# Will this change to a Trainium2 kernel pass its check?

The kernel runs 3 model parts in a row (gemma, jetmoe, whisper) on the 8 cores of one Trainium2 chip. It is written with Tile and Bass and kept as a source tree under src/, which a build step joins into one file. The check builds it, runs it in the instruction-level simulator with the race detector on, and compares the outputs with a reference. The source before the change passes.

## The change

~~~diff
--- a/src/common/plan.py
+++ b/src/common/plan.py
@@ -116,7 +116,7 @@
         "gathered": (1, 2, 3, 4, 5, 7),
         "dense": (1, 2, 3, 6),
         "cut": ({"vector": 0, "scalar": 1}, {"vector": 2, "scalar": 3}, {"vector": 4}, {"scalar": 5}),
-        "turned": ((6, 7), (6, 7), (6, 7), (6, 7)),
+        "turned": ((6, 7), (0, 1), (6, 7), (6, 7)),
         "sums": ({"vector": 0, "scalar": 1}, {"vector": 2, "scalar": 3}, {"vector": 2}, {"scalar": 3}),
     },
     "whisper": {
--- a/src/gemma/loads.py
+++ b/src/gemma/loads.py
@@ -42,8 +42,7 @@
     k.map.free(f"w{g}")
     for name in ("w_gate", "w_up"):
         k.w_all[name, g] = k.map.tile(f"w{g}", f"{name}{g}", [P, 16, 384])
-    loads = [main_rows(k, name, g, 4) for name in ("w_gate", "w_up")]
-    k.stream.section(f"gemma_gate_up{g}", loads, after=after, window=[(0, 4)])
+    k.stream.section(f"gemma_gate_up{g}", [main_rows(k, name, g, 8) for name in ("w_gate", "w_up")], after=after)
 def load_down(k, region, count, old=None):
     k.map.free(old or region)
     rows = k.ins["w_down"].rearrange("(n i p) c -> n p i c", p=P, i=2)
--- a/src/gemma/oproj.py
+++ b/src/gemma/oproj.py
@@ -14,9 +14,8 @@
     nc = k.nc
     y = k.map.bank("y", [P, COLS], turn=t)
     pairs = [(k.mixT[t][:, i // 2, i % 2, :], k.wo[:, i, :]) for i in range(16)]
-    yield from accumulate_in_steps(nc, y[:], pairs, (7, 15))
+    yield from accumulate_in_steps(nc, y[:], pairs, (7,))
     square_sum(nc, y[:], k.mine[t][:, 0:1], k.junk[:], ROOT_D)
-    yield
     nc.vector.tensor_tensor(out=k.yg[t][:], in0=y[:], in1=k.g_a2[:], op=ALU.mult)
 def scale(k, t, n):
     i, ones = 2 * "yxz".index(n), k.const.ones[landed_rows(t), 0:1]
@@ -24,7 +23,6 @@
 def residual(k, t):
     r = scale(k, t, "y")
     scaled_sum(k.nc, k.x1[:, t, :], k.yg[t][:], r, k.xs[:, t, :])
-    yield
     square_sum(k.nc, k.x1[:, t, :], k.mine[t][:, 1:2], k.junk[:], ROOT_D)
 def mlp_input(k, t):
     nc, x1 = k.nc, k.x1[:, t, :]
--- a/src/gemma/order_attention.py
+++ b/src/gemma/order_attention.py
@@ -80,33 +80,30 @@
     run(k.a3, 1)
     run(a2)
 def output(k):
-    o0, o1, o2, k.o3 = (output_projection(k, t) for t in range(NT))
-    r0, r1, *k.residuals = (residual(k, t) for t in range(NT))
+    o0, o1, o2, o3 = (output_projection(k, t) for t in range(NT))
     run(o0, 1)
     run(k.a3, 1)
-    run(o0, 2)
+    run(o0)
     run(k.a3)
+    run(o1, 1)
     share(k, 0, "y")
-    run(o0)
-    run(o1, 3)
+    run(o1)
+    run(o2, 1)
+    share(k, 1, "y")
+    k.warm(5, 5)
+    residual(k, 0)
+    run(o2)
+    mlp_input(k, 0)
     k.warm(3, 5)
-    share(k, 1, "y")
-    run(o1)
-    run(r0, 1)
-    run(o2, 1)
-    mlp_input(k, 0)
-    run(r0)
-    run(o2, 2)
-    k.warm(2, 5)
+    residual(k, 1)
+    k.warm(5, 5)
     share(k, 2, "y")
-    run(r1, 1)
-    run(o2)
-    run(k.o3, 1)
+    run(o3, 1)
+    share(k, 0, "x")
     mlp_input(k, 1)
     load_gate_up(k, 1, k.last_x1T)
-    run(r1)
-    share(k, 0, "x")
-    run(k.o3, 2)
+    run(o3)
+    k.warm(4, 5)
 def attention_half(k):
     for part in (begin, project, attention, output):
         part(k)
--- a/src/gemma/order_mlp.py
+++ b/src/gemma/order_mlp.py
@@ -3,26 +3,23 @@
 from src.gemma.down import down, output_columns
 from src.gemma.loads import load_down, load_gate_up
 from src.gemma.mlp import gate_up, gate_up_pipeline, send_hidden
-from src.gemma.oproj import mlp_input, mlp_scale, share
+from src.gemma.oproj import mlp_input, mlp_scale, residual, share
 from src.gemma.plan import place_hidden
 def first_units(k):
     k.hid = {}
     place_hidden(k, range(3))
     s0, s1, s2, s3 = (mlp_scale(k, t) for t in range(NT))
     u0, u1, u2, u3 = (gate_up(k, 0, t, t) for t in range(NT))
-    r2, r3 = k.residuals
+    share(k, 3, "y")
+    share(k, 1, "x")
     run(u0, 1)
-    share(k, 3, "y")
-    run(k.o3)
-    share(k, 1, "x")
-    run(r2, 1)
+    residual(k, 2)
     run(u0, 1)
+    share(k, 2, "x")
     mlp_input(k, 2)
-    run(r2)
     run(s0, 1)
     run(u0, 1)
-    share(k, 2, "x")
-    run(r3)
+    residual(k, 3)
     run(s0)
     run(u0)
     run(u1, 2)
--- a/src/jetmoe/combine.py
+++ b/src/jetmoe/combine.py
@@ -48,9 +48,10 @@
 def copy_sums(k, g):
     for cols, ob, name in sum_places(k, g):
         copy(k.nc, DVE if name == "vector" else ACT, k.near[in_batch(g)[0]][0:OWN, 0, cols], ob)
-def sum_batch(k, i):
+def sum_batch(k, i, dummies=0):
     for g in BATCHES[i]:
         start_sums(k, g)
+    k.warm(dummies, k.map.banks("turned")[0][0])
     k.arrivals[i].wait()
     for g in BATCHES[i]:
         finish_sums(k, g)
--- a/src/jetmoe/down.py
+++ b/src/jetmoe/down.py
@@ -58,6 +58,8 @@
         nc.tensor.wait_ge(p.sent, TB)
     elif TURN_BANKS[g] == TURN_BANKS[g - 1]:
         nc.tensor.wait_ge(p.rows[g - 1], 2)
+    elif g == 1:
+        nc.tensor.wait_ge(p.cut[0], len(CUT_BANKS[0]))
     for u, b in enumerate(TURN_BANKS[g]):
         tb = k.bank[b][:].bitcast(BF16)
         for a in range(n):
@@ -77,8 +79,8 @@
     b = k.bank
     done = {
         (p.sent, TB): [k.s_send, k.hs_all, k.wsd],
-        (p.rows[0], 2): [k.y_send[0], b[0], b[1]],
-        (p.rows[1], 2): [k.y_send[1], b[2], b[3], b[6], b[7], k.yw, k.const.ident],
+        (p.rows[0], 2): [k.y_send[0], b[6], b[7]],
+        (p.rows[1], 2): [k.y_send[1], b[0], b[1], b[2], b[3], k.yw, k.const.ident],
         (p.full[1], 1): [b[4], b[5], k.hid, *piece_slots(k, 0, FIRST)],
     }
     with critical(k, "down", done):
@@ -94,6 +96,7 @@
         for name in ("vector", "scalar"):
             for g in (0, 1):
                 cut_windows(k, p, g, name)
+            for g in (0, 1):
                 copy_rows(k, p, g, name)
         k.nc.gpsimd.wait_ge(p.freed, SEND_BEHIND)
 def last_rows_section(k, p, beside):
@@ -112,6 +115,7 @@
         k.warm(4, TURN_BANKS[2][0])
         for g in (2, 3):
             turn_windows(k, p, g)
+        k.warm(9, TURN_BANKS[0][0])
         for name in ("vector", "scalar"):
             for g in (2, 3):
                 cut_windows(k, p, g, name)
--- a/src/jetmoe/routed.py
+++ b/src/jetmoe/routed.py
@@ -43,18 +43,22 @@
             p.signal(mm, *sems, *self.blocks.used(j * NF + f))
         assert not before
 FIRST_ROWS = ((1, 2, 3), (4, 5, 0), (6, 7))
+def blocks_of(b):
+    return range(PER_BANK * b, min(PER_BANK * (b + 1), NF))
+def other_rows(first):
+    order = [(j, f) for j in range(first, ND - 2) for f in range(NF)]
+    return order + [(j, f) for b in range(N_BANKS) for j in range(ND - 2, ND) for f in blocks_of(b)]
 def gate_projection(k, p):
     wait = k.nc.tensor.wait_ge
-    groups = [[f for b in banks for f in range(PER_BANK * b, min(PER_BANK * b + PER_BANK, NF))] for banks in FIRST_ROWS]
-    order = [(j, f) for group in groups for j in range(2) for f in group]
-    order += [(j, f) for j in range(2, ND) for f in range(NF)]
+    groups = [[f for b in banks for f in blocks_of(b)] for banks in FIRST_ROWS]
+    order = [(j, f) for group in groups for j in range(2) for f in group] + other_rows(2)
     def finish_shared():
         shared_turn(k, TB - 1, k.hs_last, p)
         wait(p.blocks, ND - 1 - BLOCKS_BEFORE)
     Projection(k, p, 0).run(order, {(0, groups[1][0]): finish_shared, (0, groups[2][0]): lambda: wait(p.tile3, 4)})
 def gate_banks():
     for b in range(N_BANKS):
-        yield b, slice(PER_BANK * b, min(PER_BANK * (b + 1), NF))
+        yield b, slice(blocks_of(b).start, blocks_of(b).stop)
 def activate_gate(k, p):
     for b, fs in gate_banks():
         src, dst = SUMS.of_bank(k.bank[b], fs.stop - fs.start), k.sg[:, fs, :]
@@ -81,6 +85,6 @@
     slots = k.ring.holding(N_PIECES, 2 * N_PIECES)
     done = {(p.started, 1): [k.hid, *k.bank, *slots], (p.upped, N_BANKS): [k.sg, k.hT]}
     with critical(k, "up", done):
-        Projection(k, p, 1).run([(j, f) for j in range(ND) for f in range(NF)], freed_by_act)
+        Projection(k, p, 1).run(other_rows(0), freed_by_act)
         multiply_up(k, p)
 
--- a/src/schedule.py
+++ b/src/schedule.py
@@ -91,9 +91,9 @@
     load_first(w)
     w.warm = Warm(w, j.warm.zeros)
     before_x(w)
-    spread_vectors(w, [j.bank[b] for b in j.map.banks("turned")[1]])
+    spread_vectors(w, [j.bank[b] for b in j.map.banks("turned")[0]])
     for i in range(LAST):
-        sum_batch(j, i)
+        sum_batch(j, i, dummies=8 if i == 0 else 0)
         hand_on(j, i)
     last_rows(j, second_loads(w))
     load_third(w)
--- a/src/whisper/order.py
+++ b/src/whisper/order.py
@@ -32,7 +32,7 @@
 def first_norm(k, meanwhile):
     ln1_normalize(k)
     k.bg.run("T00 T01")
-    k.warm(3, 4)
+    k.warm(5, 4)
     ln1_transpose(k)
     out = residual_columns(k)
     project_qkv(k, 0)
~~~

## Review

The change moves jetmoe turn banks for group 1 from (6, 7) to (0, 1), reorders Gemma's output half and raises one Whisper warm count from 3 to 5. First question: how does src/jetmoe/down.py order turns, cuts and row copies, and which semaphores does it wait on?

~~~text
$ cat -n src/jetmoe/down.py | sed -n '1,80p'
1	import concourse.bass as bass
2	from src.common.matmul import copy
3	from src.common.steps import critical, step
4	from src.common.types import ACT, BF16, DVE, N_CORES, P, ts
5	from src.jetmoe.config import (
6	    COMPLETE, CUT_BANKS, DOWN, DOWN_BANKS, GROUPS, LAST, NF, N_BANKS, N_GROUPS, N_PIECES, PER_BANK, SEND_BEHIND, SUMS, TB,
7	    TURN_BANKS, WIN, in_batch,
8	)
9	from src.jetmoe.routed import slots_matmul
10	from src.jetmoe.shared import shared_down_products, take_shared_rows
11	def down_place(blk):
12	    return next((b, blk - first) for b, (first, n) in enumerate(DOWN_BANKS) if first <= blk < first + n)
13	def down_matmul(k, w, fb, blk):
14	    b, slot = down_place(blk)
15	    return slots_matmul(
16	        k, SUMS.one(k.bank[b:], slot), w, k.hid[:, fb, :],
17	        first=fb == 0, start=fb == 0 and slot == 0, stop=fb == NF - 1,
18	    )
19	def down_order(n):
20	    _, rows, col, cols = DOWN[n]
21	    groups = [GROUPS[g] for g in range(N_GROUPS) if COMPLETE[g] == n]
22	    spans = [range(first - col, first - col + count) for first, count in groups] or [range(cols)]
23	    return [(a, c) for span in spans for a in range(rows) for c in span]
24	def see_hidden(k, p, banks):
25	    if banks > p.seen:
26	        k.nc.tensor.wait_ge(p.upped, banks)
27	        p.seen = banks
28	def down_pieces(k, p, pieces):
29	    for n in pieces:
30	        row, _, col, cols = DOWN[n]
31	        piece = k.ring.take(k.nc.tensor, 2 * N_PIECES + n)
32	        order = down_order(n)
33	        ends = {sum(GROUPS[g]) - 1: p.full[g] for g in range(N_GROUPS) if COMPLETE[g] == n}
34	        for a, c in order:
35	            fb, blk = row + a, col + c
36	            need = max(down_place(blk)[0], fb // PER_BANK) + 1
37	            see_hidden(k, p, need)
38	            mm = down_matmul(k, piece[:, ts(a * cols + c, P)], fb, blk)
39	            sems = [ends[blk]] if fb == NF - 1 and blk in ends else []
40	            p.signal(mm, *(sems + [p.freed] * ((a, c) == order[-1])))
41	def cut_windows(k, p, g, name):
42	    if name not in CUT_BANKS[g]:
43	        return
44	    nc, b = k.nc, CUT_BANKS[g][name]
45	    at, n = DOWN_BANKS[b]
46	    getattr(nc, name).wait_ge(p.full[g], 1)
47	    sums = SUMS.of_bank(k.bank[b], n)
48	    for c in range(N_CORES):
49	        src = sums[:, :, bass.ds(k.start_of[c], WIN)].rearrange("p a (u r) -> p a u r", u=2)
50	        dst = k.yw[:, at : at + n, :, c, :]
51	        last = nc.vector.tensor_copy(dst, src) if name == "vector" else nc.scalar.copy(dst, src)
52	    last.then_inc(p.cut[g], 1)
53	def turn_windows(k, p, g):
54	    nc, ident = k.nc, k.const.ident
55	    first, n = GROUPS[g]
56	    nc.tensor.wait_ge(p.cut[g], len(CUT_BANKS[g]))
57	    if g == 0:
58	        nc.tensor.wait_ge(p.sent, TB)
59	    elif TURN_BANKS[g] == TURN_BANKS[g - 1]:
60	        nc.tensor.wait_ge(p.rows[g - 1], 2)
61	    for u, b in enumerate(TURN_BANKS[g]):
62	        tb = k.bank[b][:].bitcast(BF16)
63	        for a in range(n):
64	            mm = nc.tensor.transpose(tb[:, ts(a, P)], k.yw[:, first + a, u].rearrange("p s r -> p (s r)"), ident[:])
65	            p.signal(mm, *[p.turned[g]] * (a == n - 1))
66	def copy_rows(k, p, g, name):
67	    u, width = ("vector", "scalar").index(name), GROUPS[g][1] * P
68	    i, at = in_batch(g)
69	    src, dst = k.bank[TURN_BANKS[g][u]][:].bitcast(BF16)[:, 0:width], k.y_send[i][:, u, at : at + width]
70	    step(getattr(k.nc, name), [(p.turned[g], u + 1)], lambda: copy(k.nc, (DVE, ACT)[u], dst, src), p.rows[g])
71	FIRST = COMPLETE[1] + 1
72	SHARED_BEHIND = {n: n - 1 for n in range(1, TB + 1)}
73	TURN_BEHIND = COMPLETE[0] + 2
74	def piece_slots(k, first, end):
75	    return k.ring.holding(2 * N_PIECES + first, 2 * N_PIECES + end)
76	def down_section(k, p):
77	    b = k.bank
78	    done = {
79	        (p.sent, TB): [k.s_send, k.hs_all, k.wsd],
80	        (p.rows[0], 2): [k.y_send[0], b[0], b[1]],
~~~

Lines 53 to 65 show that turn_windows waits on cut[g], and on rows[g-1] where banks repeat; group 1 on banks 0 and 1 gets an added wait on cut[0]. Next: how does down_section order engines and declare its releases, and what do the later sections do?

~~~text
$ cat -n src/jetmoe/down.py | sed -n '76,145p'
76	def down_section(k, p):
77	    b = k.bank
78	    done = {
79	        (p.sent, TB): [k.s_send, k.hs_all, k.wsd],
80	        (p.rows[0], 2): [k.y_send[0], b[0], b[1]],
81	        (p.rows[1], 2): [k.y_send[1], b[2], b[3], b[6], b[7], k.yw, k.const.ident],
82	        (p.full[1], 1): [b[4], b[5], k.hid, *piece_slots(k, 0, FIRST)],
83	    }
84	    with critical(k, "down", done):
85	        for n in range(FIRST):
86	            down_pieces(k, p, [n])
87	            if n in SHARED_BEHIND:
88	                see_hidden(k, p, N_BANKS)
89	                shared_down_products(k, p, SHARED_BEHIND[n])
90	            if n == TURN_BEHIND:
91	                turn_windows(k, p, 0)
92	        turn_windows(k, p, 1)
93	        take_shared_rows(k, p)
94	        for name in ("vector", "scalar"):
95	            for g in (0, 1):
96	                cut_windows(k, p, g, name)
97	                copy_rows(k, p, g, name)
98	        k.nc.gpsimd.wait_ge(p.freed, SEND_BEHIND)
99	def last_rows_section(k, p, beside):
100	    b = k.bank
101	    loads, queue = k.stream.listed(beside)
102	    done = loads | {
103	        (p.rows[3], 2): [k.y_send[LAST], k.yw, k.const.ident, b[6], b[7]],
104	        (p.full[3], 1): [k.hid, *piece_slots(k, FIRST, len(DOWN))],
105	        (p.cut[2], 1): [b[4]],
106	        (p.cut[3], 1): [b[5]],
107	    }
108	    with critical(k, "last_rows", done):
109	        down_pieces(k, p, range(FIRST, len(DOWN)))
110	        k.nc.sync.wait_ge(p.freed, 2 * N_PIECES + FIRST + 1)
111	        k.stream.issue(queue, ())
112	        k.warm(4, TURN_BANKS[2][0])
113	        for g in (2, 3):
114	            turn_windows(k, p, g)
115	        for name in ("vector", "scalar"):
116	            for g in (2, 3):
117	                cut_windows(k, p, g, name)
118	            for g in (2, 3):
119	                copy_rows(k, p, g, name)
~~~

The down file's first part shows turn and cut waits but not the constants behind them. Question: what values does config give to DOWN_BANKS, GROUPS, COMPLETE, CUT_BANKS, TURN_BANKS and BATCHES?

~~~text
$ cat -n src/jetmoe/config.py | sed -n '1,80p'
1	from src.common.matmul import Accumulators
2	from src.common.plan import BANKS
3	from src.common.types import EIGHT, N_CORES, P
4	T = 512
5	TB = T // P
6	D = 2048
7	ND = D // P
8	E = 8
9	F = 2816
10	NF = F // P
11	FS = 1408
12	FSL = FS // N_CORES
13	FSA, FSB = P, FSL - P
14	FSJ = FSL // 16
15	DSL = D // N_CORES
16	OWN = T // N_CORES
17	QOWN = OWN // TB
18	EPS = 1e-5
19	CAP = 168
20	WIN = 32
21	STRIDE = 170
22	PER_BANK = 3
23	SUMS = Accumulators(PER_BANK, CAP, STRIDE)
24	N_BANKS = 8
25	UNIT = 2048
26	PIECE = 2 * UNIT
27	N_PIECES = ND * F // PIECE
28	BLOCKS_PER_PIECE = PIECE // P
29	RING = 11
30	EARLY = 5
31	BLOCKS_BEFORE = 11
32	GROUPS = ((0, 6), (6, 4), (10, 3), (13, 3))
33	N_GROUPS = len(GROUPS)
34	DOWN_BANKS = ((0, 3), (3, 3), (6, 2), (8, 2), (10, 3), (13, 3))
35	CUT_BANKS, TURN_BANKS, SUM_BANKS = (BANKS["jetmoe"][name] for name in ("cut", "turned", "sums"))
36	BATCHES = ((0,), (1,), (2, 3))
37	LAST = 2
38	IN_SBUF = (2, 4, 8)
39	DOWN = (
40	    [(r, 2, 0, 16) for r in range(0, 10, 2)]
41	    + [(r, 4, 0, 6) for r in range(10, 22, 4)]
42	    + [(r, 6, 6, 4) for r in range(10, 22, 6)]
43	    + [(r, 4, 10, 6) for r in range(10, 22, 4)]
44	)
45	COMPLETE = (7, 9, 12, 12)
46	SEND_BEHIND = 2 * N_PIECES + COMPLETE[1]
47	def input_shard_spec():
48	    return {
49	        "w_gate": (EIGHT, None, None),
50	        "w_up": (EIGHT, None, None),
51	        "w_down": (EIGHT, None, None),
52	        "w_sg": (None, EIGHT),
53	        "w_su": (None, EIGHT),
54	        "w_sd": (None, EIGHT),
55	    }
56	def batch_columns(i):
57	    first, (last, n) = GROUPS[BATCHES[i][0]][0], GROUPS[BATCHES[i][-1]]
58	    return slice(first * P, (last + n) * P)
59	def batch_width(i):
60	    return batch_columns(i).stop - batch_columns(i).start
61	def in_batch(g):
62	    i = next(i for i, groups in enumerate(BATCHES) if g in groups)
63	    return i, GROUPS[g][0] * P - batch_columns(i).start
~~~

COMPLETE is (7, 9, 12, 12) and CUT_BANKS come from BANKS; DOWN lists ten pieces before FIRST. The added warm in last_rows targets bank 6, which group 3 copies from. Question: where is warm defined?

~~~text
$ grep -rnE '[wW]arm' src
src/jetmoe/down.py:112:        k.warm(4, TURN_BANKS[2][0])
src/jetmoe/overflow.py:95:    k.warm(FETCH_PAD, k.map.banks("dense")[0])
src/jetmoe/order.py:1:from src.common.order import Warm, make_zeros
src/jetmoe/order.py:27:    k.warm = Warm(k, make_zeros(k, "zeros"), lambda bank: k.bank[bank])
src/whisper/order.py:35:    k.warm(3, 4)
src/whisper/order.py:52:    k.warm(2, 0)
src/whisper/order.py:56:    k.warm(1, 0)
src/whisper/order.py:67:    k.warm(1, 4)
src/whisper/order.py:121:    k.warm(1, 6)
src/whisper/order.py:125:    k.warm(1, 6)
src/whisper/order.py:130:    co_projection(k, lambda: k.warm(2, 3))
src/whisper/order.py:134:    k.warm(7, 6)
src/whisper/order.py:140:    k.warm(6, 5)
src/schedule.py:2:from src.common.order import Warm, look_back
src/schedule.py:92:    w.warm = Warm(w, j.warm.zeros)
src/gemma/order_attention.py:1:from src.common.order import Warm, make_zeros, run
src/gemma/order_attention.py:22:    k.warm = Warm(k, make_zeros(k, "w2"))
src/gemma/order_attention.py:23:    k.warm(9, 7)
src/gemma/order_attention.py:32:    k.warm(4, 4)
src/gemma/order_attention.py:92:    k.warm(3, 5)
src/gemma/order_attention.py:100:    k.warm(2, 5)
src/common/order.py:24:class Warm:
~~~

Config showed TURN_BANKS and CUT_BANKS are read from BANKS in the common plan. Question: what does the jetmoe plan give before the change for gathered, dense, cut, turned and sums?

~~~text
$ cat -n src/common/plan.py | sed -n '60,139p'
60	    return (_JETMOE[name][0] + offset, size)
61	_WHISPER = {
62	    "x": (_end(_JETMOE, "temp"), 2560),
63	    "load1": _on("sg", 0, 18432),
64	    "load2": _on("hs_all", 0, 11264),
65	    "load3": _on("shared", 8192, 8704),
66	    "keep": _on("keep", 0, 4288),
67	    "temp": _on("temp", 0, 3584),
68	    "w_mid": _on("slot5", 0, 18432),
69	    "w_up": _on("slot7", 0, 18432),
70	    "w_down": _on("slot3", 0, 18432),
71	    "memT": _on("slot9", 0, 16384),
72	    "kv": _on("routed", 0, 16384),
73	    "land": _on("slot0", 0, 16384),
74	    "small": _on("slot2", 0, 8192),
75	    "residual": _on("early", 0, 5504),
76	    "late1": _on("rows", 0, 12288),
77	    "residual2": _on("rows", 12288, 3968),
78	    "late2": _on("arrive", 0, 8192),
79	}
80	PLAN = {"all": _ALL, "gemma": _GEMMA, "jetmoe": _JETMOE, "whisper": _WHISPER}
81	BANKS = {
82	    "gemma": {
83	        "xT": (0, 1, 6),
84	        "k": 2,
85	        "v": 3,
86	        "q": (4, 5),
87	        "rot": 7,
88	        "scores": 6,
89	        "pT": 1,
90	        "mix": 7,
91	        "g_a2": 0,
92	        "g_m2": 2,
93	        "y": (2, 3),
94	        "row_y": 1,
95	        "row_x": 7,
96	        "row_z": 0,
97	        "sum_y": 0,
98	        "sum_x": 6,
99	        "sum_z": 0,
100	        "x1T": 0,
101	        "r2": 6,
102	        "w_gate": (4, 2),
103	        "w_up": (5, 3),
104	        "w_gate_section": (0, 2, 4),
105	        "w_up_section": (1, 3, 5),
106	        "y2": (6, 7),
107	    },
108	    "jetmoe": {
109	        "route": 5,
110	        "weigh": 4,
111	        "all": tuple(range(N_BANKS)),
112	        "x_turned": (6, 0),
113	        "shared": (0, 0, 6, 0),
114	        "shared_turned": (6, 7),
115	        "shared_rows": (6, 7),
116	        "gathered": (1, 2, 3, 4, 5, 7),
117	        "dense": (1, 2, 3, 6),
118	        "cut": ({"vector": 0, "scalar": 1}, {"vector": 2, "scalar": 3}, {"vector": 4}, {"scalar": 5}),
119	        "turned": ((6, 7), (6, 7), (6, 7), (6, 7)),
120	        "sums": ({"vector": 0, "scalar": 1}, {"vector": 2, "scalar": 3}, {"vector": 2}, {"scalar": 3}),
121	    },
122	    "whisper": {
123	        "hT": (7, 5),
124	        "x_own": 4,
125	        "qk": 6,
126	        "v": 7,
127	        "qkT": 5,
128	        "qkcT": 7,
129	        "self_scores": (6, 5, 7),
130	        "self_pT": 6,
131	        "self_mix": 5,
132	        "memT": (0, 1),
133	        "kv": (2, 3, 4),
134	        "kv_last": (6, 7),
135	        "columns": (5, 6),
136	        "gram": 7,
137	        "cq_rows": 0,
138	        "cq_gb": 5,
139	        "cq": 7,
~~~

Plan line 118 places cuts of group 0 on banks 0 and 1. Warm is defined at src/common/order.py line 24, called with bank 6 at down.py line 112, and plan line 119 gives turned (6, 7) for the last group too. Question: does Warm write through a Tile-tracked tile or the raw bank, and over which columns?

~~~text
$ cat -n src/common/order.py | sed -n '1,60p'
1	from concourse import mybir
2	from src.common.types import P
3	def run(steps, count=None):
4	    while count is None or count > 0:
5	        try:
6	            next(steps)
7	        except StopIteration:
8	            return
9	        if count is not None:
10	            count -= 1
11	def start_after(tc, what, earlier, reason="keep bulk loads out of the exchange's way"):
12	    data = mybir.DependencyInfo(mybir.DependencyClass.Sync, mybir.DependencyReason.DATA)
13	    tc.add_manual_dep(what, earlier.ins.name, data, reason=reason)
14	def ignore(tc, later, earlier, reason):
15	    for one in earlier:
16	        tc.declare_no_dep(later.ins, one.ins, reason=reason)
17	def look_back(nc, tiles):
18	    nc.sync.keepalive_nop([nc.sync.lower_ap(tile[:]) for tile in tiles])
19	WIDTH = 512
20	def make_zeros(k, region):
21	    zeros = k.map.tile(region, "zeros", [P, WIDTH])
22	    k.nc.vector.memset(zeros[:], 0.0)
23	    return zeros
24	class Warm:
25	    def __init__(self, k, zeros, place=None):
26	        self.k, self.zeros = k, zeros
27	        self.place = place or (lambda bank: k.map.bank(bank, [P, WIDTH]))
28	    def __call__(self, count, bank):
29	        out, zeros = self.place(bank), self.zeros
30	        for _ in range(count):
31	            self.k.nc.tensor.matmul(out[:], zeros[:, 0:P], zeros[:], start=True, stop=True)
32	class Background:
33	    def __init__(self, k, units, needs):
34	        self.k, self.units, self.needs = k, units, needs
35	        self.evacuate, self.pending = None, ""
36	        self.loads = []
37	    def run(self, names, load=True):
38	        for name in names.split():
39	            assert not self.pending or not self.needs(name, self.pending), (name, self.pending)
40	            after = self.units.pop(name)()
41	            self.settle()
42	            self.evacuate, self.pending = after, name
43	            if self.loads and load:
44	                self.k.stream.behind([self.loads.pop(0)], self.k.last)
45	    def settle(self):
46	        if self.evacuate:
47	            self.evacuate()
48	        self.evacuate, self.pending = None, ""
~~~

Warm passes k.bank[bank] for jetmoe, as src/jetmoe/order.py line 27 shows. The routed.py change reorders gate and up projection blocks for the last two j rows. Question: how do Projection.run, the block counters, activate_gate and freed_by_act depend on that order?

~~~text
$ cat -n src/jetmoe/routed.py | sed -n '1,80p'
1	from src.common.ring import Blocks, Signals
2	from src.common.steps import critical, step
3	from src.common.types import AF, ALU, P
4	from src.jetmoe.config import (
5	    BLOCKS_BEFORE, BLOCKS_PER_PIECE, ND, NF, N_BANKS, N_GROUPS, N_PIECES, PER_BANK, SUMS, TB,
6	)
7	from src.jetmoe.dispatch import evacuate_gathered
8	from src.jetmoe.shared import shared_activate, shared_turn
9	class Pipeline:
10	    def __init__(self, k):
11	        for name in ("started", "tile3", "blocks", "gated", "upped", "filled", "summed", "sent"):
12	            setattr(self, name, k.sems.one(name))
13	        for name in ("full", "cut", "turned", "rows"):
14	            setattr(self, name, k.sems.many(name, N_GROUPS))
15	        self.freed = k.ring.freed
16	        self.seen = 0
17	        self.signal = Signals()
18	def slots_matmul(k, out, lhsT, rhs, first, **how):
19	    if first:
20	        return k.nc.tensor.matmul(out, lhsT, rhs, skip_group_check=True, **how)
21	    reg = k.shape_reg
22	    return k.nc.tensor.matmul(
23	        out.shape_from_register(reg), lhsT, rhs.shape_from_register(reg), skip_group_check=True, **how
24	    )
25	class Projection:
26	    def __init__(self, k, p, phase):
27	        self.k, self.p, self.phase = k, p, phase
28	        self.blocks = Blocks(k.ring, k.nc.tensor, phase * N_PIECES, N_PIECES, BLOCKS_PER_PIECE)
29	    def run(self, order, before=()):
30	        k, p, phase = self.k, self.p, self.phase
31	        before = dict(before)
32	        for j, f in order:
33	            w = self.blocks.at(j * NF + f, P)
34	            before.pop((j, f), lambda: None)()
35	            b, slot = divmod(f, PER_BANK)
36	            mm = slots_matmul(
37	                k, SUMS.one(k.bank, f), w, k.hT[:, j, :],
38	                first=j == 0, start=j == 0 and slot == 0, stop=j == ND - 1,
39	            )
40	            sems = [p.started] if (phase, j, f) == (1, 0, 0) else []
41	            if j == ND - 1 and (slot == PER_BANK - 1 or f == NF - 1):
42	                sems.append(p.filled)
43	            p.signal(mm, *sems, *self.blocks.used(j * NF + f))
44	        assert not before
45	FIRST_ROWS = ((1, 2, 3), (4, 5, 0), (6, 7))
46	def gate_projection(k, p):
47	    wait = k.nc.tensor.wait_ge
48	    groups = [[f for b in banks for f in range(PER_BANK * b, min(PER_BANK * b + PER_BANK, NF))] for banks in FIRST_ROWS]
49	    order = [(j, f) for group in groups for j in range(2) for f in group]
50	    order += [(j, f) for j in range(2, ND) for f in range(NF)]
51	    def finish_shared():
52	        shared_turn(k, TB - 1, k.hs_last, p)
53	        wait(p.blocks, ND - 1 - BLOCKS_BEFORE)
54	    Projection(k, p, 0).run(order, {(0, groups[1][0]): finish_shared, (0, groups[2][0]): lambda: wait(p.tile3, 4)})
55	def gate_banks():
56	    for b in range(N_BANKS):
57	        yield b, slice(PER_BANK * b, min(PER_BANK * (b + 1), NF))
58	def activate_gate(k, p):
59	    for b, fs in gate_banks():
60	        src, dst = SUMS.of_bank(k.bank[b], fs.stop - fs.start), k.sg[:, fs, :]
61	        step(k.nc.scalar, [(p.filled, b + 1)], lambda: k.nc.scalar.activation(dst, src, AF.Silu), p.gated)
62	def multiply_up(k, p):
63	    for b, fs in gate_banks():
64	        src, dst, sg = SUMS.of_bank(k.bank[b], fs.stop - fs.start), k.hid[:, fs, :], k.sg[:, fs, :]
65	        waits = [(p.filled, N_BANKS + b + 1)]
66	        step(k.nc.vector, waits, lambda: k.nc.vector.tensor_tensor(dst, src, sg, ALU.mult), p.upped)
67	def gate_section(k, p):
68	    nc = k.nc
69	    slots = k.ring.holding(0, N_PIECES)
70	    used = [k.hsT, k.hs_last, k.sg_last, k.rstd, k.const.ident, k.sg, k.hT, k.gT, k.slot_rstd, *k.bank]
71	    with critical(k, "gate", {(p.tile3, 4): used + slots}):
72	        k.shape_reg = nc.tensor.shape_register(0)
73	        nc.tensor.move_shape([k.shape_reg], [[(1, k.n_slots)]])
74	        shared_activate(k, TB - 1, p)
75	        evacuate_gathered(k, range(BLOCKS_BEFORE, ND - 1), signal=p.blocks)
76	        gate_projection(k, p)
77	        activate_gate(k, p)
78	def up_section(k, p):
79	    wait = k.nc.tensor.wait_ge
80	    freed_by_act = {(0, PER_BANK * b): lambda b=b: wait(p.gated, b + 1) for b in range(N_BANKS)}
~~~

Warm writes all 512 columns through place, and routed.py shows filled is raised per bank at j = ND-1, now bank by bank in ascending order. The new order alternates between pieces. Question: do Blocks.at and Blocks.used accept blocks of two pieces interleaved, and how is freed counted?

~~~text
$ cat -n src/common/ring.py | sed -n '1,80p'
1	from dataclasses import dataclass
2	@dataclass
3	class Feed:
4	    ring: "Ring"
5	    first: int
6	    sources: list
7	    window: int = None
8	    def listed(self):
9	        return self.ring.holding(self.first, self.first + len(self.sources))
10	    def load(self, sync):
11	        ring = self.ring
12	        for i, (src, shape) in enumerate(self.sources, self.first):
13	            if i >= ring.count:
14	                sync.wait_ge(ring.freed, i - ring.count + 1)
15	            if self.window and i >= self.window:
16	                ring.take(sync, i - self.window)
17	            size = 1
18	            for extent in shape:
19	                size *= extent
20	            dst = ring.slots[i % ring.count][:, 0:size]
21	            if len(shape) == 2:
22	                dst = dst.rearrange("p (a d) -> p a d", a=shape[0])
23	            sync.dma_start(out=dst, in_=src).then_inc(ring.fed[i % ring.count], 16)
24	class Ring:
25	    def __init__(self, sems, count):
26	        self.count, self.slots = count, []
27	        self.fed = sems.many("fed", count)
28	        self.freed = sems.one("freed")
29	    def holding(self, first, end):
30	        return [self.slots[i % self.count] for i in range(first, min(end, first + self.count))]
31	    def feed(self, first, sources, window=None):
32	        return Feed(self, first, sources, window)
33	    def take(self, engine, i):
34	        engine.wait_ge(self.fed[i % self.count], 16 * (i // self.count + 1))
35	        return self.slots[i % self.count]
36	class Signals:
37	    def __init__(self):
38	        self.owed = []
39	    def __call__(self, instruction, *sems):
40	        queue = [*self.owed, *sems]
41	        if queue:
42	            instruction.then_inc(queue[0], 1)
43	        self.owed = queue[1:]
44	class Blocks:
45	    def __init__(self, ring, engine, first, count, per_piece):
46	        self.ring, self.engine, self.first, self.per_piece = ring, engine, first, per_piece
47	        self.left, self.pieces = [per_piece] * count, []
48	    def at(self, n, width):
49	        i, at = divmod(n, self.per_piece)
50	        while len(self.pieces) <= i:
51	            self.pieces.append(self.ring.take(self.engine, self.first + len(self.pieces)))
52	        return self.pieces[i][:, at * width : (at + 1) * width]
53	    def used(self, n):
54	        i = n // self.per_piece
55	        self.left[i] -= 1
56	        return [] if self.left[i] else [self.ring.freed]
~~~

The jetmoe critical sections declare what they release through the done map. Question: how does critical turn done into Tile dependencies, and does step place waits and increments in order on one engine?

~~~text
$ cat -n src/common/steps.py | sed -n '1,60p'
1	from src.common.types import ALU, as_ap
2	def critical(k, name, done):
3	    return k.tc.tile_critical(name=name, done={key: [as_ap(tile) for tile in tiles] for key, tiles in done.items()})
4	def step(engine, waits, issue, raises=None):
5	    for sem, value in waits:
6	        engine.wait_ge(sem, value)
7	    done = issue()
8	    return done if raises is None else done.then_inc(raises, 1)
9	def gated(nc, func, out, gate, up, scale, scratch, sems=None):
10	    scaled, active, other = scratch
11	    pe, dve, act = sems or (None, None, None)
12	    def behind(*waits):
13	        return waits if sems else ()
14	    def multiply(waits, dst, a, b):
15	        step(nc.vector, waits, lambda: nc.vector.tensor_tensor(out=dst, in0=a, in1=b, op=ALU.mult), dve)
16	    multiply(behind((pe, 1)), scaled, gate, scale)
17	    step(nc.scalar, behind((dve, 1)), lambda: nc.scalar.activation(out=active, in_=scaled, func=func), act)
18	    multiply(behind((pe, 2)), other, up, scale)
19	    multiply(behind((act, 1), (dve, 2)), out, active, other)
~~~

Pieces 9 and 10 of each phase are still freed in ascending order, and jetmoe warm writes bank 6 in last_rows. The candidate hazard is a PE write to bank 6 beside a DVE read in one critical section. Question: what do the docs say about critical sections, done and how the race detector treats PSUM?

~~~text
$ grep -rnE 'race detector|[Rr]ace.*PSUM|PSUM.*race|tile_critical' docs
(library or docs, not printed)
~~~

The grep pointed to memories/02-psum.md lines 189 and 206 on bank conflicts. Question: does the rule cover a PE matmul write to a bank while the Vector engine reads the same bank?

~~~text
$ cat -n docs/trainium-docs/memories/02-psum.md | sed -n '180,212p'
(library or docs, not printed)
~~~

The open point is the warm call that follows turn_windows for group 3. Does the check report the bank 6 race?

## Verdict

1. The change moves group 1's turns to banks 0 and 1, reorders the last projection rows and Gemma's output half, and adds dummy matmuls.
2. Banks 0 and 1: turn_windows already waits for cut[0] and cut[1], and done releases both at rows[1]. Closed. Full[1] precedes turn 0 on PE (COMPLETE[1] and TURN_BEHIND are both 9), so the earlier cut of group 1 cannot block.
3. Projection order: at j = 14, f = 11 block 319 ends piece 9, before piece 10 ends at block 351. Freed rises in the old order (ring.py 44 to 56), and filled still rises bank by bank. Closed.
4. Decisive: in last_rows PE runs turn_windows for group 3 into banks 6 and 7, then warm(9, 6). Warm writes all 512 columns of bank 6. On the vector engine copy_rows for group 3 reads bank 6 after turned[3] reaches 1. For group 3 turn_windows waits for cut[3] and rows[2]; no wait for rows[3] stands before the warm, and Tile puts none between the instructions of a section's body. So nothing orders this PE write and this DVE read of bank 6, and they conflict.

Forecast: data race.

## The check

~~~text
tile_stack_gemma_jetmoe_whisper_b.py: 50 modules, 3280 lines
E   concourse.bass_interp.WorkerRaceCondition: Worker process crashed during simulation: 1 (exit code 1), 2 (exit code 1), 3 (exit code 1), 4 (exit code 1), 5 (exit code 1), 6 (exit code 1), 7 (exit code 1), 8 (exit code 1)
E   Worker 1 raised bass_rust.PsumBankConflict: PSUM bank conflict (core 0): DVE READ(jetmoe_all_111_4092) and the earlier PE WRITE(jetmoe_all_111_4092) both use PSUM bank 6, partitions 0-31, and nothing orders them: the earlier instruction is PE instruction #4951 and engine DVE is only synchronized with PE instructions through #4947. Two engines may not access one 2048-byte PSUM bank within the same 32-partition quadrant at the same time, reads included and whether or not their bytes overlap (here partitions 0-127 on PE and 0-127 on DVE): the bank is one single-ported RAM per partition and the hardware does not arbitrate. On trn2 the NEFF runs to completion and NRT reports TRAINIUM_NC_ERROR_TYPE_PSUM_COLLISION (NRT_EXEC_COMPLETED_WITH_ERR, code 1004), a colliding read can return corrupted data and a colliding Activation or DVE write is mostly dropped; measured for every pairing of a PE write, an Activation read or write and a DVE read or write in one block, clean across quadrants and across banks. Order the two with a semaphore wait, or put them on different banks. (neuron-cc's sche
E   Prior Instruction I-7619 :  PE Matmult out=[dt.float32@jetmoe_all_111_4092_set:[[512, 128], [1, 512]]] in=[dt.bfloat16@jetmoe_zeros_3698_set:[[512, 128], [1, 512]], dt.bfloat16@jetmoe_zeros_3698_set:[[512, 128], [1, 128]]] start_tensor_calc=True stop_tensor_calc=True tile_size=(128, 128) tile_position=(0, 0)  layer=timed_kernel
E   Current Instruction I-7640 : DVE TensorCopy wait:S[turned3]>=1 out=[dt.bfloat16@jetmoe_y_send2_6313_set+384:[[1536, 128], [1, 384]]] in=[dt.bfloat16@jetmoe_all_111_4092_set:[[1024, 128], [1, 384]]]  update:S[rows3]++1 layer=timed_kernel
E   Prior WRITE AP: PhysicalAccessPattern(ap=[[512, 128], [1, 512]], offset=0, dtype=dt.float32, dynamic_ap_info=None, memref='jetmoe_all_111_4092', memsetref='jetmoe_all_111_4092_set', shape_register=None, bass_ap=None)
E   Current READ AP: PhysicalAccessPattern(ap=[[1024, 128], [1, 384]], offset=0, dtype=dt.bfloat16, dynamic_ap_info=None, memref='jetmoe_all_111_4092', memsetref='jetmoe_all_111_4092_set', shape_register=None, bass_ap=None)
E   Prior Instruction Traceback:
E     File "test_sim_stack_gemma_jetmoe_whisper_b.py", line 1161, in test_tile_stack_gemma_jetmoe_whisper_b
E       _rtest()
E     File "test_sim_stack_gemma_jetmoe_whisper_b.py", line 867, in test_tile_stack_gemma_jetmoe_whisper_b
E       _ret = tile_stack_gemma_jetmoe_whisper_b_kernel(tc, ins, outs)
E     File "src/main.py:17, in tile_stack_gemma_jetmoe_whisper_b_kernel
E       schedule__run_program(*layers)
E     File "src/schedule.py:124, in schedule__run_program
E       schedule__jetmoe_to_whisper(j, w)
E     File "src/schedule.py:98, in schedule__jetmoe_to_whisper
E       jetmoe_order__last_rows(j, whisper_loads__second_loads(w))
E     File "src/jetmoe/order.py:102, in jetmoe_order__last_rows
E       jetmoe_down__last_rows_section(k, k.p, beside)
E     File "src/jetmoe/down.py:118, in jetmoe_down__last_rows_section
E       k.warm(9, jetmoe_config__TURN_BANKS[0][0])
E     File "src/common/order.py:31, in __call__
E       self.k.nc.tensor.matmul(out[:], zeros[:, 0:common_types__P], zeros[:], start=True, stop=True)
E   Current Instruction Traceback:
E     File "test_sim_stack_gemma_jetmoe_whisper_b.py", line 1161, in test_tile_stack_gemma_jetmoe_whisper_b
E       _rtest()
E     File "test_sim_stack_gemma_jetmoe_whisper_b.py", line 867, in test_tile_stack_gemma_jetmoe_whisper_b
E       _ret = tile_stack_gemma_jetmoe_whisper_b_kernel(tc, ins, outs)
E     File "src/main.py:17, in tile_stack_gemma_jetmoe_whisper_b_kernel
E       schedule__run_program(*layers)
E     File "src/schedule.py:124, in schedule__run_program
E       schedule__jetmoe_to_whisper(j, w)
E     File "src/schedule.py:98, in schedule__jetmoe_to_whisper
E       jetmoe_order__last_rows(j, whisper_loads__second_loads(w))
E     File "src/jetmoe/order.py:102, in jetmoe_order__last_rows
E       jetmoe_down__last_rows_section(k, k.p, beside)
E     File "src/jetmoe/down.py:123, in jetmoe_down__last_rows_section
E       jetmoe_down__copy_rows(k, p, g, name)
E     File "src/jetmoe/down.py:72, in jetmoe_down__copy_rows
E       common_steps__step(getattr(k.nc, name), [(p.turned[g], u + 1)], lambda: common_matmul__copy(k.nc, (common_types__DVE, common_types__ACT)[u], dst, src), p.rows[g])
...
E       common_steps__step(getattr(k.nc, name), [(p.turned[g], u + 1)], lambda: common_matmul__copy(k.nc, (common_types__DVE, common_types__ACT)[u], dst, src), p.rows[g])
E     File "src/common/matmul.py:14, in common_matmul__copy
E       return nc.vector.tensor_copy(out, in_) if engine == common_types__DVE else nc.scalar.copy(out=out, in_=in_)
E   (The other workers' errors are in this exception's `raised`, and on stderr.)
1 failed
~~~

## Finding the cause

The check reports the forecast conflict: DVE reads bank 6 beside the PE warm of line 118. Group 2's cut bank 4 could hold the dummies outside the section instead. Question: which Whisper lines claim the x_own bank, and where are cut banks named?

~~~text
$ grep -rnE '"x_own"|CUT_BANKS|TURN_BANKS|k\.bank =|place_last_bank|def second_loads' src
src/jetmoe/down.py:6:    COMPLETE, CUT_BANKS, DOWN, DOWN_BANKS, GROUPS, LAST, NF, N_BANKS, N_GROUPS, N_PIECES, PER_BANK, SEND_BEHIND, SUMS, TB,
src/jetmoe/down.py:7:    TURN_BANKS, WIN, in_batch,
src/jetmoe/down.py:42:    if name not in CUT_BANKS[g]:
src/jetmoe/down.py:44:    nc, b = k.nc, CUT_BANKS[g][name]
src/jetmoe/down.py:56:    nc.tensor.wait_ge(p.cut[g], len(CUT_BANKS[g]))
src/jetmoe/down.py:59:    elif TURN_BANKS[g] == TURN_BANKS[g - 1]:
src/jetmoe/down.py:62:        nc.tensor.wait_ge(p.cut[0], len(CUT_BANKS[0]))
src/jetmoe/down.py:63:    for u, b in enumerate(TURN_BANKS[g]):
src/jetmoe/down.py:71:    src, dst = k.bank[TURN_BANKS[g][u]][:].bitcast(BF16)[:, 0:width], k.y_send[i][:, u, at : at + width]
src/jetmoe/down.py:115:        k.warm(4, TURN_BANKS[2][0])
src/jetmoe/down.py:118:        k.warm(9, TURN_BANKS[0][0])
src/jetmoe/config.py:35:CUT_BANKS, TURN_BANKS, SUM_BANKS = (BANKS["jetmoe"][name] for name in ("cut", "turned", "sums"))
src/jetmoe/plan.py:46:    k.bank = [None, *(m.bank("all", [P, 512], turn=i) for i in range(1, N_BANKS))]
src/jetmoe/plan.py:47:def place_last_bank(k):
src/whisper/prologue.py:48:    pt = k.map.bank("x_own", [80, 2, T], BF16)
src/whisper/loads.py:18:def second_loads(k):
src/schedule.py:16:from src.jetmoe.plan import add_slots, place_gates, place_last_bank, place_ring
src/schedule.py:60:    place_last_bank(j)
src/common/plan.py:124:        "x_own": 4,
~~~

The traceback names lines 118 and 123 of the changed down.py for the two accesses. Question: what stands at the end of last_rows_section now, for moving the warm past the section?

~~~text
$ cat -n src/jetmoe/down.py | sed -n '100,128p'
100	                copy_rows(k, p, g, name)
101	        k.nc.gpsimd.wait_ge(p.freed, SEND_BEHIND)
102	def last_rows_section(k, p, beside):
103	    b = k.bank
104	    loads, queue = k.stream.listed(beside)
105	    done = loads | {
106	        (p.rows[3], 2): [k.y_send[LAST], k.yw, k.const.ident, b[6], b[7]],
107	        (p.full[3], 1): [k.hid, *piece_slots(k, FIRST, len(DOWN))],
108	        (p.cut[2], 1): [b[4]],
109	        (p.cut[3], 1): [b[5]],
110	    }
111	    with critical(k, "last_rows", done):
112	        down_pieces(k, p, range(FIRST, len(DOWN)))
113	        k.nc.sync.wait_ge(p.freed, 2 * N_PIECES + FIRST + 1)
114	        k.stream.issue(queue, ())
115	        k.warm(4, TURN_BANKS[2][0])
116	        for g in (2, 3):
117	            turn_windows(k, p, g)
118	        k.warm(9, TURN_BANKS[0][0])
119	        for name in ("vector", "scalar"):
120	            for g in (2, 3):
121	                cut_windows(k, p, g, name)
122	            for g in (2, 3):
123	                copy_rows(k, p, g, name)
~~~

The grep showed x_own claimed at src/whisper/prologue.py line 48, bank 4 in plan.py line 124. Moving the nine dummies behind the section, onto group 2's cut bank, lets Tile order them after cut[2]. Does the kernel pass the check with that order?

The message names PSUM bank 6: PE matmul I-7619, a write from k.warm at src/jetmoe/down.py line 118, and DVE copy I-7640 from copy_rows at line 123, which waits for turned3 >= 1 and raises rows3. In the last_rows section, PE runs the turns of group 3 into banks 6 and 7 and then nine dummies into TURN_BANKS[0][0], which is bank 6 as well. The vector copy waits for the turn into bank 6, but no wait makes PE hold the dummies until that copy is done, and Tile puts none between the instructions of a section's body. So the dummies may overwrite the turned rows with zeros while they are read. The line that set it off is the added k.warm(9, TURN_BANKS[0][0]).

~~~diff
--- a/src/jetmoe/down.py
+++ b/src/jetmoe/down.py
@@ -115,10 +115,10 @@
         k.warm(4, TURN_BANKS[2][0])
         for g in (2, 3):
             turn_windows(k, p, g)
-        k.warm(9, TURN_BANKS[0][0])
         for name in ("vector", "scalar"):
             for g in (2, 3):
                 cut_windows(k, p, g, name)
             for g in (2, 3):
                 copy_rows(k, p, g, name)
+    k.warm(9, CUT_BANKS[2]["vector"])
 
~~~

The kernel likely passes. The dummies stand behind the section on bank 4, so Tile orders them after cut[2] through the done map, and they no longer meet the copies of banks 6 and 7. A later Whisper tile on bank 4 likely waits for them.

~~~text
tile_stack_gemma_jetmoe_whisper_b.py: 50 modules, 3280 lines
Relative error of output 0 in the simulator: 7.878e-03
Relative error of output 1 in the simulator: 8.922e-03
Relative error of output 2 in the simulator: 1.004e-02
1 passed
~~~

The fix was run again with one part left out at a time (lines of the changed kernel):
- src/jetmoe/down.py:118: needed; without it: E   concourse.bass_interp.WorkerRaceCondition: Worker process crashed during simulation: 1 (exit code 1), 2 (exit code 1), 3 (exit code 1), 4 (exit code 1), 5 (exit code 1), 6 (exit code 1), 7 (exit c
- src/jetmoe/down.py:124: not needed, the check passes without it.

What is left of the fix, which passes:

~~~diff
--- a/src/jetmoe/down.py
+++ b/src/jetmoe/down.py
@@ -115,7 +115,6 @@
         k.warm(4, TURN_BANKS[2][0])
         for g in (2, 3):
             turn_windows(k, p, g)
-        k.warm(9, TURN_BANKS[0][0])
         for name in ("vector", "scalar"):
             for g in (2, 3):
                 cut_windows(k, p, g, name)
~~~

## Why

In `last_rows_section` of `src/jetmoe/down.py`, PE transposes group 3 into banks 6 and 7. The added `k.warm(9, TURN_BANKS[0][0])` then has PE write all 512 columns of bank 6. The vector engine's `copy_rows` reads bank 6 after `turned[3]` reaches 1, and no wait on `rows[3]` holds the dummies back. The check raised `PsumBankConflict` on bank 6 between one of these PE writes and that copy. Leaving out that one line, with the rest of the change kept, passed; the dummies that the fix placed behind the section were not needed.

In these runs, dummies on bank 6 after group 3's turns, with no wait for its copy, failed, while the four dummies ahead of group 2's turns, and group 3's turns behind the wait on `rows[2]`, held.

Read before the verdict: src/jetmoe/down.py:1-80, src/jetmoe/down.py:76-145, src/jetmoe/config.py:1-80, src/common/plan.py:60-139, src/common/order.py:1-60, src/jetmoe/routed.py:1-80, src/common/ring.py:1-80, src/common/steps.py:1-60, docs/trainium-docs/memories/02-psum.md:180-212.
